# Will this change to a Trainium2 kernel pass its check?

The kernel runs 3 model parts in a row (mamba780, stable3, mt5d) on the 8 cores of one Trainium2 chip. It is written with Tile and Bass and kept as a source tree under src/, which a build step joins into one file. The check builds it, runs it in the instruction-level simulator with the race detector on, and compares the outputs with a reference. The source before the change passes.

## The change

~~~diff
--- a/src/common/stream.py
+++ b/src/common/stream.py
@@ -43,6 +43,8 @@
                     sync.wait_ge(sem, seen[sem.num])
                 seen[sem.num] = seen.get(sem.num, 0) + 16
                 sync.dma_start(out=dst, in_=src, max_dma_last_dim=LONGEST).then_inc(sem, 16)
+    def yielding(self):
+        self.depth = SHALLOW
     def hold(self, tile):
         sync = self.core.nc.sync
         sync.keepalive_nop([sync.lower_ap(tile[:])])
--- a/src/mamba780/outproj.py
+++ b/src/mamba780/outproj.py
@@ -40,7 +40,7 @@
         self.exchange.send(y[:])
         return y0
     def store(self):
-        pool, y0 = self.core.nc.gpsimd, self.y0
-        pool.dma_start(out=self.core.outs[0][:, :], in_=y0[:, : c.D])
-        pool.tensor_copy(y0[:, c.D :], y0[:, : c.TWICE])
+        nc, y0 = self.core.nc, self.y0
+        nc.sync.dma_start(out=self.core.outs[0][:, :], in_=y0[:, : c.D])
+        nc.gpsimd.tensor_copy(y0[:, c.D :], y0[:, : c.TWICE])
 
--- a/src/mt5d/layer.py
+++ b/src/mt5d/layer.py
@@ -1,14 +1,18 @@
 from src.common.exchange import Exchange
 from src.common.types import BF, CORES, F32, P
+from src.common.warm import Warmer
 from src.mt5d import attention, mlp, norm, output
 from src.mt5d import config as c
 from src.mt5d.blocks import SLOTS
 def cross_half(core, w, x, keys, values, heads):
     columns = norm.Columns(core, w, x, 1, 7, "t_hc")
     queries = attention.Queries(core, columns.gained, w.w["cq"], SLOTS, 1, "t_cqps")
+    warm = Warmer(core, 0, "cross")
+    warm.run(4, 128)
     queries.run(3)
     root = columns.root()
     heads.place(lambda: queries.run(SLOTS.count - 3), root)
+    warm.run(4, 128)
     def scores(g, i):
         cols = slice(i * c.PIECE, (i + 1) * c.PIECE)
         return [(heads.block(g, s), keys[:, SLOTS.per_group * g + s, cols]) for s in range(SLOTS.per_group)]
@@ -27,18 +31,17 @@
     core.nc.gpsimd.memset(hidden[:, n:], 0.0)
     rows = core.arena.over("t_wqkv", [c.T, CORES, c.COLS], BF, name="t_everyy")
     by_sender = hidden[:, :n].rearrange("p (r f) -> p r f", r=CORES)
-    exchange = Exchange(core, every_h[:], every_r[:], every_x[:], by_sender, rows[:], far.buffer()[:])
+    exchange = Exchange(core, every_h[:], every_r[:], every_x[:], by_sender, far.buffer()[:], rows[:])
     columns = norm.Columns(core, w, x, 2, 1, "t_hm")
     exchange.send(columns.gained[:].rearrange("p j q -> p (j q)"))
     exchange.send(columns.root()[:])
     exchange.send(x[:].rearrange("p j q -> p (j q)"))
-    hid = mlp.hidden(core, w, every_h, every_r)
-    exchange.send(hid[:].rearrange("p m t -> p (m t)"))
+    far.part()
+    exchange.send(mlp.hidden(core, w, every_h, every_r)[:].rearrange("p m t -> p (m t)"))
     residual = output.residual(core, w, every_x)
     far.part()
+    exchange.send(far.own()[:])
     exchange.send(mlp.down(core, w, hidden, residual)[:])
-    far.part()
-    exchange.send(far.own()[:])
     core.nc.sync.dma_start(out=core.outs[2][:, :], in_=rows[:].rearrange("t r f -> t (r f)"))
     far.store()
 
--- a/src/mt5d/memory.py
+++ b/src/mt5d/memory.py
@@ -1,5 +1,5 @@
 from src.common.matmul import chain
-from src.common.transpose import transpose_blocks
+from src.common.transpose import transpose
 from src.common.types import BF, P
 from src.mt5d import config as c
 def transposed(core, w):
@@ -7,7 +7,8 @@
     out = w.region.tile([P, c.KD, c.MEM], BF, name="t_memt")
     for m in range(c.MB):
         ps = core.arena.bank(2 + m % 2, [P, c.KD, P], BF, name=f"t_memps{m}")
-        transpose_blocks(core, ps, w.mem[:, m, :], range(c.KD))
+        for j in range(c.KD):
+            transpose(core, ps[:, j, :], w.mem[:, m, j :: c.KD])
         (nc.vector.tensor_copy if m % 2 else nc.scalar.copy)(out[:, :, m * P : (m + 1) * P], ps[:])
     return out
 def keys(core, w, memt):
--- a/src/mt5d/output.py
+++ b/src/mt5d/output.py
@@ -5,7 +5,7 @@
 def residual(core, w, every):
     by_block = core.arena.over("t_wcq", [P, c.KD, CORES, c.MINE], F32, name="t_everyxj")
     core.nc.gpsimd.tensor_copy(by_block[:], every[:].rearrange("p r (j q) -> p j r q", q=c.MINE))
-    ps = core.arena.bank(0, [c.T, c.D], name="t_xps")
+    ps = core.arena.bank(2, [c.T, c.D], name="t_xps")
     for j in range(c.KD):
         transpose(core, ps[:, j * P : (j + 1) * P], by_block[:, j, :, :].rearrange("p r q -> p (r q)"))
     out = w.acts.tile([c.T, c.COLS], F32, name="t_xrows")
--- a/src/mt5d/plan.py
+++ b/src/mt5d/plan.py
@@ -31,7 +31,7 @@
         load = self.core.stream.load
         for n in ("ck", "cv"):
             w = self.w[n] = self.region.tile([P, c.KD, c.SLOT], BF, name="t_w" + n)
-            load(w, (w[:], stream.rows_by_block(self._dram(n), P)))
+            load(w, (w[:].rearrange("p j c -> p (j c)"), self._dram(n).rearrange("(p j) c -> p (j c)", p=P)))
     def load_o(self, half):
         if half == 0:
             self.o = stream.Pieces(self.core, self.region, c.KD, c.KD // 2, c.D, "t_wo")
--- a/src/schedule.py
+++ b/src/schedule.py
@@ -1,5 +1,4 @@
 from src.common.consts import Consts
-from src.common.stream import SHALLOW
 from src.common.warm import Warmer
 from src.handover import Handover
 from src.mamba780 import layer as mamba
@@ -81,7 +80,7 @@
     mix.pairs(0, 8, 4, cached)
     sc.chunk()
     cached.load_last()
-    stream.depth = SHALLOW
+    stream.yielding()
     out.load_near()
     sm.row_parts(2, sc.out)
     mix.pairs(8, 8, 6, cached)
@@ -98,7 +97,6 @@
     t.load_memory_weights()
     t.load_o(0)
     t.load_o(1)
-    t.load_cq()
     mix.group_total(2)
     mix.begin(new, new_token.v)
     mix.fold(0, 24)
@@ -112,22 +110,24 @@
     mixes = handover.mixes(mix.finish(40, 48))
     mask = mt5_self.causal(core, t)
     h_self, h_cross = Heads(core, t, PAIRS, "t_qself"), Heads(core, t, SLOTS, "t_qcross")
-    Warmer(core, 7, "mixes").run(12)
+    Warmer(core, 7, "mixes").run(20)
     x2 = handover.near(out, y0)
     memt = mt5_memory.transposed(core, t)
     far = oproj.Far(core, s, mixes, out, y0, x2)
+    stream.hold(x2)
+    t.load_cq()
+    out.load_far()
     h, root, x0 = mt5_norm.first(core, t, x2)
     rows = handover.qkv(mt5_self.project(core, t, h, root))
     handover.source(mt5_memory.keys(core, t, memt), mt5_memory.values(core, t, memt))
     stream.hold(handover.keys)
     t.load_co()
-    out.load_far()
     t.load_gate_up()
     t.load_down()
+    m_out.store()
+    far.store_near()
     Warmer(core, 7, "qkv").run(6)
     xs = mt5_self.run(core, t, rows, x0, mask, h_self)
     xc = mt5.cross_half(core, t, xs, handover.keys, handover.values, h_cross)
-    m_out.store()
-    far.store_near()
     mt5.mlp_half(core, t, xc, far)
 
--- a/src/stable3/oproj.py
+++ b/src/stable3/oproj.py
@@ -34,7 +34,7 @@
         self.every = self.w.late.tile([c.B, CORES, c.FAR], BF, name="s_rest")
         return self.every
     def store_near(self):
-        self.core.nc.gpsimd.dma_start(out=self.core.outs[1][:, : c.X2], in_=self.x2[:].rearrange("p r f -> p (r f)"))
+        self.core.nc.sync.dma_start(out=self.core.outs[1][:, : c.X2], in_=self.x2[:].rearrange("p r f -> p (r f)"))
     def store(self):
         self.core.nc.sync.dma_start(out=self.core.outs[1][:, c.X2 :], in_=self.every[:].rearrange("p r f -> p (r f)"))
 
~~~

## Review

The diff moves far.part() and far.own() in src/mt5d/layer.py, swaps two Exchange arguments, and sends store_near to the sync queue in src/stable3/oproj.py. The question for this read of the whole of oproj.py: which engines do part, own and buffer use, which banks and tiles do they write, and does own depend on the number of part calls?

~~~text
$ cat -n src/stable3/oproj.py | sed -n '1,60p'
1	from concourse import bass
2	from src.common.matmul import chain
3	from src.common.types import BF, CORES, P
4	from src.stable3 import config as c
5	def residual(core, x, first, width):
6	    return core.consts.shift[:], x[:, bass.ds(core.pid * width + first, width)]
7	def head(every, h):
8	    first = h // c.HEADS * c.HEADS * c.B + h % c.HEADS
9	    return every[:, first : first + c.HEADS * (P - 1) + 1 : c.HEADS]
10	def near(core, w, every, out, x):
11	    ps = core.arena.bank(5, [P, c.NEAR], name="s_nearps")
12	    pairs = [residual(core, x, 0, c.NEAR)]
13	    chain(core.nc, ps[:], pairs + [(head(every, h), out.near[:, h, :]) for h in range(c.D // c.E)])
14	    own = w.late.tile([c.B, c.NEAR], BF, name="s_ynear")
15	    core.nc.vector.tensor_copy(own[:], ps[: c.B, :])
16	    return own
17	class Far:
18	    def __init__(self, core, w, every, out, x, x2):
19	        self.core, self.w, self.mixes, self.out, self.x, self.x2 = core, w, every, out, x, x2
20	        self.done, self.heads = 0, c.D // c.E
21	    def part(self):
22	        if self.done == 0:
23	            self.ps = self.core.arena.bank(0, [P, c.FAR], name="s_farps")
24	            lhsT, rhs = residual(self.core, self.x, c.X2, c.FAR)
25	            self.core.nc.tensor.matmul(self.ps[:], lhsT=lhsT, rhs=rhs, start=True, stop=False)
26	        for h in range(self.done, self.done + self.heads // 2):
27	            self.core.nc.tensor.matmul(self.ps[:], lhsT=head(self.mixes, h), rhs=self.out.far[h * 2 // self.heads][:, h % (self.heads // 2), :], start=False, stop=h == self.heads - 1)
28	        self.done += self.heads // 2
29	    def own(self):
30	        own = self.w.late.tile([c.B, c.FAR], BF, name="s_yfar")
31	        self.core.nc.vector.tensor_copy(own[:], self.ps[: c.B, :])
32	        return own
33	    def buffer(self):
34	        self.every = self.w.late.tile([c.B, CORES, c.FAR], BF, name="s_rest")
35	        return self.every
36	    def store_near(self):
37	        self.core.nc.gpsimd.dma_start(out=self.core.outs[1][:, : c.X2], in_=self.x2[:].rearrange("p r f -> p (r f)"))
38	    def store(self):
39	        self.core.nc.sync.dma_start(out=self.core.outs[1][:, c.X2 :], in_=self.every[:].rearrange("p r f -> p (r f)"))
~~~

In oproj.py lines 21 to 32, the first part starts s_farps in bank 0 on the tensor engine, the second stops it, and own copies it on the vector engine. The diff now puts mlp.hidden between the two parts. The question: which places in the whole of src name a bank, and which of them use bank 0 or bank 2 near s_farps and t_xps?

~~~text
$ grep -rnE 'bank\(|banks\(|PSUM|psum' src
src/main.py:32:    with tc.sbuf_pool(name="arena", bufs=1) as sbuf, tc.psum_pool(name="banks", bufs=1) as psum:
src/main.py:33:        core = Core(tc, ins, outs, Arena(sbuf, psum))
src/stable3/norm.py:28:        ps = core.arena.bank(bank, [P, blocks, P], BF, name=f"s_xt{bank}")
src/stable3/values.py:12:        self.total = core.arena.bank(5, [P, c.HEADS, c.B], name="s_lps")
src/stable3/values.py:30:        self.sums = core.arena.bank(0, [P, c.PAIRS, 2, c.HEADS], name="s_ops")
src/stable3/values.py:37:        ps = core.arena.bank(bank, [P, count, parts, c.HEADS], name=f"s_pvps{first}")
src/stable3/tables.py:23:        ps = core.arena.bank(1, [P, c.BLOCKS, c.E], BF, name="s_tableps")
src/stable3/fold.py:18:        self.ps, self.columns = [bank(4 + i, [P, HALF], name=f"s_qkvps{i}") for i in range(2)], bank(0, [P, BLOCKS], name="s_biasps")
src/stable3/fold.py:39:        ps = self.core.arena.bank(PAIRS[self.turn % 2], [P, 2, 512], name=f"s_foldps{k}")
src/stable3/scores.py:12:        ps = core.arena.bank(3 - k % 2, [P, c.HEADS, c.PAIRS, 2], name=f"s_qsps{k}")
src/stable3/scores.py:31:            self.ps = self.core.arena.bank((2, 6, 7)[bank], [P, PAIRS_A_BANK, c.COMBOS, c.HEADS], name=f"s_sps{bank}")
src/stable3/softmax.py:21:        ps = self.core.arena.bank(bank, [c.B, c.HEADS, c.SHI], name=f"s_maxps{g}")
src/stable3/softmax.py:29:        ps = core.arena.bank(bank, [P, GROUP], BF, name=f"s_maxrow{g}")
src/stable3/qkv.py:31:        ps = self.core.arena.bank(2, [c.E, c.HEADS, c.B], BF, name="s_qtps")
src/stable3/oproj.py:11:    ps = core.arena.bank(5, [P, c.NEAR], name="s_nearps")
src/stable3/oproj.py:23:            self.ps = self.core.arena.bank(0, [P, c.FAR], name="s_farps")
src/stable3/keys.py:23:    def _bank(self, b):
src/stable3/keys.py:24:        return self.core.arena.bank(b, [P, PER_BANK, P], BF, name=f"s_kt{self.done}bank{b}")
src/stable3/keys.py:26:        ps = self._bank(bank)
src/mamba780/mix.py:7:    ps = core.arena.bank(6, [P, c.T], name="m_linkps")
src/mamba780/mix.py:14:    ps = core.arena.bank(2, [P, c.VB, P], BF, name="m_valps")
src/mamba780/mix.py:25:    ps = core.arena.bank(3, [P, c.VB, c.T], name="m_mixps")
src/mamba780/mix.py:43:    total = core.arena.bank(2, [P, 1], name="m_sqps")
src/mamba780/inproj.py:10:        ps = a.bank(bank, [P, count, c.T], BF, name=f"m_xt{bank}")
src/mamba780/inproj.py:25:    ps = a.bank(6, [P, c.T], F32, name="m_rps")
src/mamba780/inproj.py:33:        self.ps = core.arena.bank(bank, [P, blocks, c.T], F32, name=name)
src/mamba780/decay.py:8:    ps = core.arena.bank(6, [P, c.HEADS], F32, name="m_dtps")
src/mamba780/decay.py:23:    ps = a.bank(6, [P, c.HEADS], F32, name="m_runps")
src/mamba780/decay.py:29:        ps = a.bank(bank, [P, len(heads), c.T], F32, name=f"m_runb{bank}")
src/mamba780/vectors.py:23:        ps = core.arena.bank(7, [P, c.HEADS, c.KD], BF, name="m_wdtps")
src/mamba780/conv.py:24:    ps = core.arena.bank(bank, [P, len(blocks), c.T], name=f"m_conv{bank}")
src/mamba780/outproj.py:20:            ps = core.arena.bank(4 + b, [P, PER_BANK], name=f"m_yps{b}")
src/mamba780/outproj.py:35:        ps = core.arena.bank(1, [P, c.COLS], name="m_ysum")
src/common/warm.py:6:        self.out = core.arena.bank(bank, [P, COLS], F32, name="warm_" + name)
src/common/arena.py:34:    def __init__(self, sbuf, psum):
src/common/arena.py:35:        self.sbuf, self.psum = sbuf, psum
src/common/arena.py:46:    def bank(self, first, shape, dtype=F32, name=None):
src/common/arena.py:47:        return self.psum.tile(list(shape), dtype, offset=first * BANK, name=name)
src/common/vectors.py:7:    ps = core.arena.bank(bank, [P, n + n % 2], BF, name=name)
src/common/vectors.py:11:    ps = core.arena.bank(bank, [partitions, row.shape[1]], name=name)
(58 lines in all)
~~~

That list was cut at 40 of 58 lines before src/mt5d, so it shows s_farps in bank 0 but not who else of mt5d uses banks 0 and 2. The question for this one: which banks do the tiles of src/mt5d/mlp.py take?

~~~text
$ grep -rnE 'bank\(|Queries\(|Columns\(|acts\.tile|arena\.over|region\.tile|def |bank\b.*=|Warmer' src/mt5d/mlp.py
4:def hidden(core, w, every, root):
5:    nc, t = core.nc, w.acts.tile
8:        ps = parts[n] = core.arena.bank(bank, [P, c.HB, c.T], name="t_ps" + n)
21:def down(core, w, every, residual):
22:    nc, t = core.nc, w.acts.tile
23:    ps = core.arena.bank(6, [P, c.COLS], name="t_yps")
~~~

The question for this one over src/mt5d: which bank number does each mt5d tile take, above all t_xps, the t_hm and t_hc columns, and any in bank 0?

~~~text
$ grep -rnE 'bank\(|Queries\(|Columns\(|arena\.over|Warmer\(' src/mt5d
src/mt5d/selfattn.py:21:    ps = core.arena.bank(4, [c.T, 3, c.COLS], name="t_qkvps")
src/mt5d/selfattn.py:29:    banks = [core.arena.bank(5 + i, [P, c.KD, c.T], BF, name=f"t_qktps{i}") for i in range(2)]
src/mt5d/norm.py:9:    raw = core.arena.bank(6, [P, c.KD, c.T], BF, name="t_xtps")
src/mt5d/norm.py:30:        core, ps = self.core, self.core.arena.bank(self.bank, [P, c.MINE], name=self.name + "ps")
src/mt5d/output.py:6:    by_block = core.arena.over("t_wcq", [P, c.KD, CORES, c.MINE], F32, name="t_everyxj")
src/mt5d/output.py:8:    ps = core.arena.bank(0, [c.T, c.D], name="t_xps")
src/mt5d/layer.py:7:    columns = norm.Columns(core, w, x, 1, 7, "t_hc")
src/mt5d/layer.py:8:    queries = attention.Queries(core, columns.gained, w.w["cq"], SLOTS, 1, "t_cqps")
src/mt5d/layer.py:28:    rows = core.arena.over("t_wqkv", [c.T, CORES, c.COLS], BF, name="t_everyy")
src/mt5d/layer.py:31:    columns = norm.Columns(core, w, x, 2, 1, "t_hm")
src/mt5d/mlp.py:8:        ps = parts[n] = core.arena.bank(bank, [P, c.HB, c.T], name="t_ps" + n)
src/mt5d/mlp.py:23:    ps = core.arena.bank(6, [P, c.COLS], name="t_yps")
src/mt5d/memory.py:9:        ps = core.arena.bank(2 + m % 2, [P, c.KD, P], BF, name=f"t_memps{m}")
src/mt5d/memory.py:17:        ps = core.arena.bank(3 + i, [c.SLOT, c.PIECE], name=f"t_ckps{i}")
src/mt5d/memory.py:23:    ps = core.arena.bank(2, [P, c.MB, c.SLOT], name="t_cvps")
src/mt5d/attention.py:9:        self.ps = core.arena.bank(bank, [P, blocks.count, c.MINE], name=name)
src/mt5d/attention.py:29:            ps = core.arena.bank(self.score_banks[g], [c.ROWS, self.pieces, 512 if self.pieces > 1 else width], name=f"{name}s{g}")
src/mt5d/attention.py:34:        out_ps = core.arena.bank(self.out_bank, [P, blocks.count, 2 * c.MINE], name=name + "o")
src/mt5d/attention.py:37:            tp = core.arena.bank(self.tp_bank + g, [size, parts, c.ROWS], BF, name=f"{name}tp{g}")
src/mt5d/attention.py:43:                total = core.arena.bank(self.sum_bank[0], [P, c.ROWS], name=f"{name}total{g}")
src/mt5d/attention.py:56:    ps = core.arena.bank(bank, [P, c.KD, c.MINE], name=name + "ps")
~~~

The two lists show t_xps in bank 0 before the change, s_farps in bank 0, t_hmps in bank 1 and t_yps in bank 6, while mlp.py line 8 takes its banks from a loop whose numbers they did not show. The question for mlp.py: which banks does hidden take, and do they meet s_farps in bank 0, which is now open across hidden?

~~~text
$ cat -n src/mt5d/mlp.py | sed -n '1,40p'
1	from src.common.matmul import chain
2	from src.common.types import ACT, ALU, BF, CORES, F32, P
3	from src.mt5d import config as c
4	def hidden(core, w, every, root):
5	    nc, t = core.nc, w.acts.tile
6	    parts = {}
7	    for bank, n in ((4, "gate"), (5, "up")):
8	        ps = parts[n] = core.arena.bank(bank, [P, c.HB, c.T], name="t_ps" + n)
9	        for m in range(c.HB):
10	            dst = ps[:, m, :].rearrange("p (r q) -> p r q", q=c.MINE)
11	            chain(nc, dst, [(w.w[n][:, j, m * P : (m + 1) * P], every[:, :, j * c.MINE : (j + 1) * c.MINE]) for j in range(c.KD)])
12	    spread = root[:].rearrange("p r q -> p (r q)").unsqueeze(1).to_broadcast([P, c.HB, c.T])
13	    scaled = {}
14	    for n in ("gate", "up"):
15	        scaled[n] = t([P, c.HB, c.T], F32, name="t_" + n)
16	        nc.vector.tensor_tensor(scaled[n][:], parts[n][:], spread, op=ALU.mult)
17	    nc.scalar.activation(scaled["gate"][:], scaled["gate"][:], ACT.Gelu_apprx_tanh)
18	    out = t([P, c.HB, c.T], BF, name="t_hid")
19	    nc.vector.tensor_tensor(out[:], scaled["gate"][:], scaled["up"][:], op=ALU.mult)
20	    return out
21	def down(core, w, every, residual):
22	    nc, t = core.nc, w.acts.tile
23	    ps = core.arena.bank(6, [P, c.COLS], name="t_yps")
24	    chain(nc, ps[:], [(every[:, k * c.T : k * c.T + P], w.w["down"][:, k, :]) for k in range(CORES * c.HB)])
25	    y = t([c.T, c.COLS], BF, name="t_y")
26	    nc.vector.tensor_tensor(y[:], ps[: c.T, :], residual[:], op=ALU.add)
27	    return y
~~~

mlp.py line 7 answers it: hidden takes banks 4 and 5 and line 23 takes bank 6, not bank 0. From the diff hunk on src/mt5d/layer.py and the attention.py list, the open hazard is the new warm_cross tile in bank 0 and the swapped exchange order. The question for layer.py: which banks do scores, out and sums of the cross half take, and which regions hold every_h, every_r, every_x and hidden?

~~~text
$ cat -n src/mt5d/layer.py | sed -n '1,46p'
1	from src.common.exchange import Exchange
2	from src.common.types import BF, CORES, F32, P
3	from src.mt5d import attention, mlp, norm, output
4	from src.mt5d import config as c
5	from src.mt5d.blocks import SLOTS
6	def cross_half(core, w, x, keys, values, heads):
7	    columns = norm.Columns(core, w, x, 1, 7, "t_hc")
8	    queries = attention.Queries(core, columns.gained, w.w["cq"], SLOTS, 1, "t_cqps")
9	    queries.run(3)
10	    root = columns.root()
11	    heads.place(lambda: queries.run(SLOTS.count - 3), root)
12	    def scores(g, i):
13	        cols = slice(i * c.PIECE, (i + 1) * c.PIECE)
14	        return [(heads.block(g, s), keys[:, SLOTS.per_group * g + s, cols]) for s in range(SLOTS.per_group)]
15	    def value(i, b):
16	        first = b * c.MB * c.SLOT + i * c.SLOT
17	        return values[:, first : first + P]
18	    mixed = attention.Attention(core, w, heads, c.MB, P, ((3, 5), 1, 7, 0), "t_ca").run(scores, value)
19	    weight = lambda j, m: w.w["co"][:, j * c.D + m * P : j * c.D + (m + 1) * P]
20	    return attention.add_projection(core, w, x, mixed, weight, SLOTS, 3, "t_x2")
21	def mlp_half(core, w, x, far):
22	    t, n = w.acts.tile, CORES * c.HB * c.T
23	    every_h = t([P, CORES, c.KD * c.MINE], BF, name="t_everyh")
24	    every_r = t([P, CORES, c.MINE], F32, name="t_everyr")
25	    every_x = t([P, CORES, c.KD * c.MINE], F32, name="t_everyx")
26	    hidden = t([P, n + c.PAD], BF, name="t_everyhid")
27	    core.nc.gpsimd.memset(hidden[:, n:], 0.0)
28	    rows = core.arena.over("t_wqkv", [c.T, CORES, c.COLS], BF, name="t_everyy")
29	    by_sender = hidden[:, :n].rearrange("p (r f) -> p r f", r=CORES)
30	    exchange = Exchange(core, every_h[:], every_r[:], every_x[:], by_sender, rows[:], far.buffer()[:])
31	    columns = norm.Columns(core, w, x, 2, 1, "t_hm")
32	    exchange.send(columns.gained[:].rearrange("p j q -> p (j q)"))
33	    exchange.send(columns.root()[:])
34	    exchange.send(x[:].rearrange("p j q -> p (j q)"))
35	    hid = mlp.hidden(core, w, every_h, every_r)
36	    exchange.send(hid[:].rearrange("p m t -> p (m t)"))
37	    residual = output.residual(core, w, every_x)
38	    far.part()
39	    exchange.send(mlp.down(core, w, hidden, residual)[:])
40	    far.part()
41	    exchange.send(far.own()[:])
42	    core.nc.sync.dma_start(out=core.outs[2][:, :], in_=rows[:].rearrange("t r f -> t (r f)"))
43	    far.store()
~~~

layer.py line 18 passes banks (3, 5), 1, 7 and 0 to the attention, and line 20 passes 3; the sends of lines 32 to 41 follow the list of line 30, and the diff swaps the last pair in both. It also shows the landing tiles of lines 23 to 28 but not what guards a peer's write into them. The question for src/common/exchange.py, named in line 1: who increments, who waits, and what makes the landing memory of rows and s_rest free before a peer writes?

~~~text
$ cat -n src/common/exchange.py | sed -n '1,70p'
1	from src.common.types import CORES
2	GROUP = [list(range(CORES))]
3	TO_ALL = "R p f -> S p R f"
4	BY_RECEIVER = "R p (S f) -> S p R f"
5	class Exchange:
6	    def __init__(self, core, *outs, stream=None):
7	        self.outs = outs
8	        self.scope = core.tc.collective(replica_groups=GROUP, shared_outs=list(outs), sems=len(outs), stream=stream)
9	        self.cc = self.scope.__enter__()
10	        self.sent = 0
11	    def send(self, *sources, patterns=None, alone=False):
12	        cc, first = self.cc, self.sent
13	        self.sent += len(sources)
14	        outs, sems = self.outs[first : self.sent], cc.sems[first : self.sent]
15	        patterns = patterns or [TO_ALL] * len(sources)
16	        incs = []
17	        for dst, src, sem, pattern in zip(outs, sources, sems, patterns):
18	            form = {"rearrange" if pattern == BY_RECEIVER else "repeat": pattern}
19	            incs.append(cc.remote_dma_broadcast_einops(dst, src, remote_sem=sem, **form))
20	        for dst, sem, inc in zip(outs, sems, incs):
21	            cc.wait_inc(sem, inc, acquire=[dst], block_collective=alone)
22	        if self.sent == len(self.outs):
23	            self.scope.__exit__(None, None, None)
24	def gather(core, dst, src, pattern=TO_ALL, stream=None):
25	    Exchange(core, dst, stream=stream).send(src, patterns=[pattern])
~~~

exchange.py answers it: line 8 opens one scope with every landing tile and one semaphore per tile, lines 14 and 21 pair them in send order, so the swap stays matched; what its entry waits for is in the library and open. From the grep, arena.py lines 46 and 47 give banks a fixed offset. The question for arena.py: how are region tiles and over placed, and can moving load_cq and load_far change offsets?

~~~text
$ cat -n src/common/arena.py | sed -n '1,60p'
1	from src.common.types import BF, BYTES, F32
2	BANK = 2048
3	SBUF_PLAN = {
4	    "kt": (0, 71_680),
5	    "vc": (71_680, 51_200),
6	    "vlast": (0, 10_240),
7	    "l1": (71_680, 51_200),
8	    "wqkv": (122_880, 38_496),
9	    "so": (122_880, 20_480),
10	    "l2b": (143_360, 17_920),
11	    "mw": (161_376, 33_952),
12	    "l2": (161_376, 33_952),
13	    "keep": (195_328, 17_248),
14	    "tw": (10_240, 61_440),
15	    "tm": (71_680, 51_200),
16	    "l3": (161_376, 33_952),
17	}
18	def size_of(shape, dtype):
19	    need = BYTES[dtype]
20	    for n in shape[1:]:
21	        need *= n
22	    return -(-need // 32) * 32
23	class Region:
24	    def __init__(self, arena, name):
25	        self.arena, self.name = arena, name
26	        self.at, self.size = SBUF_PLAN[name]
27	        self.end = self.at + self.size
28	    def tile(self, shape, dtype=BF, name=None):
29	        need = size_of(shape, dtype)
30	        assert self.at + need <= self.end, f"region {self.name} is full at {name}: {need} > {self.end - self.at}"
31	        offset, self.at = self.at, self.at + need
32	        return self.arena.place(offset, shape, dtype, name)
33	class Arena:
34	    def __init__(self, sbuf, psum):
35	        self.sbuf, self.psum = sbuf, psum
36	        self.places = {}
37	    def region(self, name):
38	        return Region(self, name)
39	    def place(self, offset, shape, dtype, name):
40	        self.places[name] = (offset, size_of(shape, dtype))
41	        return self.sbuf.tile(list(shape), dtype, offset=offset, name=name)
42	    def over(self, old, shape, dtype=BF, name=None):
43	        at, size = self.places[old]
44	        assert size_of(shape, dtype) <= size, f"{name} does not fit over {old}"
45	        return self.place(at, shape, dtype, name)
46	    def bank(self, first, shape, dtype=F32, name=None):
47	        return self.psum.tile(list(shape), dtype, offset=first * BANK, name=name)
~~~

arena.py lines 28 to 32 answer it: a region hands out offsets in call order, so moved calls can shift tiles, and lines 42 to 45 reuse the recorded offset of a named tile. The diff moves load_cq from just behind load_o to behind memory.transposed. The question for src/mt5d/plan.py: which region and place do t_wcq, t_wo, ck, cv, co and t_memt take, and whose bytes lie beneath?

~~~text
$ cat -n src/mt5d/plan.py | sed -n '1,70p'
1	from src.common import stream, vectors
2	from src.common.types import BF, CORES, F32, P
3	from src.mt5d import config as c
4	class Gains:
5	    def __init__(self, core):
6	        self.rows = core.consts.keep.tile([3 * c.KD, P], BF, name="t_rows")
7	        for i, n in enumerate(("g_a", "g_c", "g_m")):
8	            stream.small(core, self.rows[i * c.KD : (i + 1) * c.KD, :], vectors.rows_of(core.ins["mt5d_" + n]), "gpsimd")
9	    def columns(self, core):
10	        ps = vectors.columns(core, self.rows, 1, "t_rowps")
11	        outs = [core.consts.keep.tile([P, 3, c.KD], dtype, name=n) for dtype, n in ((BF, "t_gains"), (F32, "t_gains32"))]
12	        for out in outs:
13	            core.nc.vector.tensor_copy(out[:].rearrange("p i j -> p (i j)"), ps[:])
14	        return outs
15	class Weights:
16	    def __init__(self, core, gains, mem_side):
17	        self.core = core
18	        self.region, self.mem_side = core.arena.region("tw"), mem_side
19	        self.acts = core.arena.region("l3")
20	        self.w = {}
21	        self.gains, self.gains32 = gains
22	    def load_qkv(self):
23	        w = self.w["qkv"] = self.region.tile([P, 3, c.KD, c.COLS], BF, name="t_wqkv")
24	        parts = [(w[:, i, :, :], stream.rows_by_block(self._dram(n), P)) for i, n in enumerate("qkv")]
25	        self.core.stream.load(w, *parts)
26	    def load_memory(self):
27	        load = self.core.stream.load
28	        self.mem = self.region.tile([P, c.MB, c.D], BF, name="t_mem")
29	        load(self.mem, (self.mem[:], self.core.ins["mt5d_mem"].rearrange("(p m) d -> p m d", m=c.MB)))
30	    def load_memory_weights(self):
31	        load = self.core.stream.load
32	        for n in ("ck", "cv"):
33	            w = self.w[n] = self.region.tile([P, c.KD, c.SLOT], BF, name="t_w" + n)
34	            load(w, (w[:], stream.rows_by_block(self._dram(n), P)))
35	    def load_o(self, half):
36	        if half == 0:
37	            self.o = stream.Pieces(self.core, self.region, c.KD, c.KD // 2, c.D, "t_wo")
38	        self.o.load(self._dram("o"), first=half, last=half + 1)
39	    def load_co(self):
40	        w = self.w["co"] = self.region.tile([c.SLOT, CORES * c.D], BF, name="t_wco")
41	        self.core.stream.load(w, (w[:].rearrange("p (j c) -> p j c", j=CORES), stream.rows_by_block(self._dram("co"), c.SLOT)))
42	    def load_cq(self):
43	        size = c.KD * c.D
44	        w = self.w["cq"] = self.region.tile([P, size + c.PAD], BF, name="t_wcq")
45	        self.core.nc.gpsimd.memset(w[:, size:], 0.0)
46	        self.core.stream.load(w, (w[:, :size].rearrange("p (j c) -> p j c", j=c.KD), stream.rows_by_block(self._dram("cq"), P)))
47	    def load_gate_up(self):
48	        load = self.core.stream.load
49	        for n in ("gate", "up"):
50	            w = self.w[n] = self.region.tile([P, c.KD, c.HID], BF, name="t_w" + n)
51	            load(w, (w[:], stream.rows_by_block(self._dram(n), P)))
52	    def load_down(self):
53	        load = self.core.stream.load
54	        w = self.w["down"] = self.region.tile([P, CORES * c.HB, c.COLS], BF, name="t_wdown")
55	        load(w, (w[:], stream.rows_by_block(self._dram("down"), P)))
56	    def _dram(self, n):
57	        return self.core.ins["mt5d_w_" + n][:, :]
~~~

plan.py answers it: t_wqkv to t_wdown come from region tw, bytes 10,240 to 71,680, and acts are l3; its line 23 is t_wqkv and line 44 t_wcq; memory.transposed takes t_memt from w.region, now ahead of t_wcq. Which bytes lie beneath stays open. The question for the whole of src: which region do out.load_far, late and the handover tiles use, and who reads depth?

~~~text
$ grep -rnE 'region\(|late\.tile|def load_far|def load_near|Pieces\(|over\(|mem_side\.|depth|def yielding|def transpose|def run\(self, *(n|count|[a-z]+,)|LONGEST' src
src/stable3/norm.py:22:def transposed(core, w, xn):
src/stable3/values.py:8:        nc, t, parts = core.nc, w.late.tile, len(c.PARTS)
src/stable3/values.py:14:        self.folded = core.arena.over("s_qspread", [P, c.PAIRS, parts, c.HEADS], BF, name="s_pv")
src/stable3/values.py:21:        core, nc, t, parts = self.core, self.core.nc, self.w.late.tile, len(c.PARTS)
src/stable3/plan.py:9:        region = core.arena.region("wqkv")
src/stable3/plan.py:10:        self.small = core.arena.region("l2")
src/stable3/plan.py:11:        self.late = core.arena.region("l2b")
src/stable3/plan.py:58:        self.core, self.at = core, core.arena.region("kt").at
src/stable3/plan.py:66:    def transposed_chunk(self, i):
src/stable3/plan.py:71:        region = core.arena.region("vc")
src/stable3/plan.py:75:        region = self.core.arena.region("vlast")
src/stable3/plan.py:88:        region = core.arena.region("so")
src/stable3/plan.py:96:    def load_near(self):
src/stable3/plan.py:98:    def load_far(self):
src/stable3/oproj.py:14:    own = w.late.tile([c.B, c.NEAR], BF, name="s_ynear")
src/stable3/oproj.py:30:        own = self.w.late.tile([c.B, c.FAR], BF, name="s_yfar")
src/stable3/oproj.py:34:        self.every = self.w.late.tile([c.B, CORES, c.FAR], BF, name="s_rest")
src/handover.py:11:        self.every = w.late.tile([s.E, self.size + s.PAD], BF, name="s_every")
src/handover.py:16:        tm = self.mem_side = core.arena.region("tm")
src/mamba780/inproj.py:6:def transposed_input(core, w, g_a):
src/mamba780/inproj.py:35:    def run(self, count=c.KD):
src/mamba780/plan.py:8:        mw, acts = core.arena.region("mw"), core.arena.region("l1")
src/mamba780/plan.py:13:        self.w_u = stream.Pieces(core, mw, c.KD, 4, c.VAL, "m_wu")
src/mamba780/plan.py:14:        self.w_pg = stream.Pieces(core, mw, c.KD, 6, c.PG, "m_wpg")
src/mamba780/plan.py:15:        self.w_z = stream.Pieces(core, mw, c.KD, 4, c.VAL, "m_wz")
src/schedule.py:84:    stream.depth = SHALLOW
src/schedule.py:89:    handover = Handover(core, s)
src/common/transpose.py:1:def transpose(core, out, in_):
src/common/transpose.py:5:def transpose_blocks(core, out, src, blocks):
src/common/warm.py:7:    def run(self, times, cols=COLS):
src/common/arena.py:37:    def region(self, name):
src/common/arena.py:42:    def over(self, old, shape, dtype=BF, name=None):
src/common/stream.py:6:LONGEST = 2560
src/common/stream.py:27:        self.next, self.depth = 0, DEPTH
src/common/stream.py:32:            sem = self.sems[self.next % self.depth]
src/common/stream.py:41:                sem = self.sems[(first + i) % self.depth]
src/common/stream.py:45:                sync.dma_start(out=dst, in_=src, max_dma_last_dim=LONGEST).then_inc(sem, 16)
src/common/consts.py:7:        nc, keep = core.nc, core.arena.region("keep")
src/mt5d/output.py:6:    by_block = core.arena.over("t_wcq", [P, c.KD, CORES, c.MINE], F32, name="t_everyxj")
src/mt5d/layer.py:28:    rows = core.arena.over("t_wqkv", [c.T, CORES, c.COLS], BF, name="t_everyy")
(48 lines in all)
~~~

The grep answers it in part: stable3/plan.py lines 71 to 88 and handover.py line 16 name regions vc, vlast, so and tm, late is l2b by stable3/plan.py line 11, and depth is read in stream.py lines 32 and 41 and set in schedule.py line 84. The question for stream.py: can yielding, the changed ck and cv loads or stores on sync disturb the counts of the load semaphores?

~~~text
$ cat -n src/common/stream.py | sed -n '1,70p'
1	from concourse import bass
2	from src.common.types import BF, BYTES, P
3	DEPTH = 12
4	SHALLOW = 5
5	PIECE = 170_000
6	LONGEST = 2560
7	def rows_by_block(src, width):
8	    return src.rearrange("(j p) c -> p j c", p=width)
9	def columns(src, core, first, step, width):
10	    return src[:, bass.ds(core.sync_pid * step + first, width)]
11	def small(core, dst, src, engine="scalar"):
12	    return getattr(core.nc, engine).dma_start(out=dst, in_=src)
13	def pieces(dst, src):
14	    size = dst.shape[0] * BYTES[dst.dtype]
15	    for n in dst.shape[1:]:
16	        size *= n
17	    blocks = dst.shape[1] if len(dst.shape) > 2 else 1
18	    parts = min(blocks, -(-size // PIECE))
19	    if parts == 1:
20	        return [(dst, src)]
21	    rows = [slice(blocks * i // parts, blocks * (i + 1) // parts) for i in range(parts)]
22	    return [(dst[:, r, :], src[:, r, :]) for r in rows]
23	class Stream:
24	    def __init__(self, core):
25	        self.core = core
26	        self.sems = [core.tc.alloc_semaphore(f"stream{i}") for i in range(DEPTH)]
27	        self.next, self.depth = 0, DEPTH
28	    def load(self, tile, *loads):
29	        todo = [piece for dst, src in loads for piece in pieces(dst, src)]
30	        done, count = {}, {}
31	        for _ in todo:
32	            sem = self.sems[self.next % self.depth]
33	            self.next += 1
34	            count[sem.num] = count.get(sem.num, 0) + 16
35	            done[sem.num] = sem
36	        values = {(sem, count[num]): [tile] for num, sem in done.items()}
37	        sync, seen = self.core.nc.sync, {}
38	        with self.core.tc.tile_critical(done=values):
39	            first = self.next - len(todo)
40	            for i, (dst, src) in enumerate(todo):
41	                sem = self.sems[(first + i) % self.depth]
42	                if seen.get(sem.num):
43	                    sync.wait_ge(sem, seen[sem.num])
44	                seen[sem.num] = seen.get(sem.num, 0) + 16
45	                sync.dma_start(out=dst, in_=src, max_dma_last_dim=LONGEST).then_inc(sem, 16)
46	    def hold(self, tile):
47	        sync = self.core.nc.sync
48	        sync.keepalive_nop([sync.lower_ap(tile[:])])
49	class Pieces:
50	    def __init__(self, core, region, blocks, per_tile, cols, name):
51	        self.core, self.per_tile = core, per_tile
52	        self.tiles = [region.tile([P, per_tile, cols], BF, name=f"{name}{i}") for i in range(blocks // per_tile)]
53	    def load(self, src, first=0, last=None, beside=None):
54	        for i, tile in list(enumerate(self.tiles))[first:last]:
55	            rows = rows_by_block(src[i * self.per_tile * P : (i + 1) * self.per_tile * P, :], P)
56	            if beside:
57	                small(self.core, tile[:], rows, beside)
58	            else:
59	                self.core.stream.load(tile, (tile[:], rows))
60	    def block(self, k, first, last):
61	        return self.tiles[k // self.per_tile][:, k % self.per_tile, first:last]
~~~

stream.py answers it in part: stores carry none of its semaphores, lines 13 to 22 make one piece of a two-dimensional ck or cv, and lines 42 to 44 wait within one load. Reuse by a later load rests on line 38, and the diff moves load_cq and out.load_far. The question for the library pages: what does a tile_critical do when its done semaphore still serves an earlier load?

~~~text
$ grep -rnE 'tile_critical|done=|critical.*(sem|clear)|(sem|clear).*critical' docs
(library or docs, not printed)
~~~

The Tile page, 02-tile.md lines 140 to 149, answers it in part: done values count from a section's entry, so sections may share a semaphore. The bodies of transpose.py and warm.py, the schedule around the moves and the collective's library code were not read; they stay open. The question for the check: does any of them spoil a result that the lines read otherwise support?

## Verdict

1. Banks: s_farps (bank 0, oproj.py 21-32) now stays open across mlp.hidden and the residual. hidden uses banks 4 and 5, down bank 6 (mlp.py 7, 23), and t_hmps bank 1. t_xps formerly used banks 0 and 1 before s_farps; it moves to banks 2 and 3. That closes the clash. warm_cross takes bank 0 earlier, before the attention is built; its body is open but likely harmless.
2. Exchange: landing tiles, semaphores and sends pair by position (exchange.py 14-21). Arguments and sends are swapped alike, so s_rest gets far.own and rows gets down. One scope covers both landing tiles; its library entry was not read.
3. Memory: regions hand out offsets in call order (arena.py 28-32). t_memt and t_wcq change places in tw with the same total; over looks t_wcq up by name. Tile likely orders the overlaps. The place of out.load_far was not read through.
4. Values: ck and cv now put row p*KD+j at partition p, block j; memt takes columns j::KD, the same permutation of the contraction. The sums should agree; transpose's body is open.
5. Stream: yielding sets the same depth (stream.py 27-41). Stores on sync carry no stream semaphore. Shared semaphores count from section entry per the Tile page. The sync hold on x2 waits for earlier work, so a cycle is unlikely.
6. The bank clash weighs most, and the move to bank 2 closes it.

Forecast: passes.

## The check

~~~text
tile_stack_mamba780_stable3_mt5d.py: 45 modules, 1783 lines
Relative error of output 0 in the simulator: 4.538e-03
Relative error of output 1 in the simulator: 5.551e-03
Relative error of output 2 in the simulator: 8.191e-03
1 passed
~~~

## What the pass rests on

The check answers that nothing left open spoils the result: it passed with three errors below 1e-2. The choice to test is line 8 of src/mt5d/output.py, bank 2 for t_xps while s_farps holds bank 0. The question for the Tile page: what happens when a tile is placed over one that is used again later, a deadlock at the build or a bad read?

~~~text
$ grep -rnE 'offset=|overlap|tile slot|released? (it|when|by|after|before)|use.*after.*release' docs/trainium-docs/programming-models/02-tile.md
(library or docs, not printed)
~~~

Line 48 of 02-tile.md answers it: a tile placed with offset= gets its first write only after the last use of every tile that was written before it on the same bytes, so the transposes would wait for own of s_farps. Whether that cycles depends on whether later matmuls can overtake. The question for the same page: does the scheduler keep traced order on an engine, and what of a cycle?

~~~text
$ grep -rnE '[Ii]nstruction order|traced order|out of order|program order|deadlock|reorder|priorit' docs/trainium-docs/programming-models/02-tile.md
(library or docs, not printed)
~~~

Line 110 of 02-tile.md answers the first half: under the default scheduler an idle engine takes the ready instruction of best priority, usually but not always the first traced; line 557 says a manual schedule keeps the written order of its region on each engine it lists, and what a cycle gives was not shown. The question for src: does the kernel trace its engines under a manual schedule?

~~~text
$ grep -rnE 'manual_schedule|engines=|TileContext|scheduler|priority|instruction_order' src
src/main.py:35:        with tc.manual_schedule():
src/stable3/keys.py:19:    def pump(self, units, engines="vavav", banks=BEFORE):
~~~

src/main.py line 35 answers it: the kernel is traced inside tc.manual_schedule() without a list of engines. Which engines that covers, and how a cycle ends, rests on the library. The question for the Tile page: what does a manual schedule without a list cover, and what is printed when the written order cannot go on?

~~~text
$ grep -rnE 'manual_schedule|[Mm]anual schedule' docs/trainium-docs/programming-models/02-tile.md
(library or docs, not printed)
~~~

Line 184 of 02-tile.md answers it: inside such a region, without a list, all engines issue in written order; the text printed for a cycle was not shown. The second half of s_farps is then behind the t_xps transposes of output.py lines 8 to 10. The question for the run: does the kernel still build when t_xps returns to bank 0?

Bank 2 for t_xps keeps residual's transposes off the bytes of s_farps, which the first far.part opens in bank 0 before mlp.hidden. In bank 0, the first write of t_xps must wait for the last use of s_farps, the vector copy in far.own. That copy needs the second far.part, whose matmuls stand behind the transposes in the written order of the tensor engine, kept by tc.manual_schedule in src/main.py line 35. The cycle should end in a deadlock at the build.

~~~diff
--- a/src/mt5d/output.py
+++ b/src/mt5d/output.py
@@ -5,7 +5,7 @@
 def residual(core, w, every):
     by_block = core.arena.over("t_wcq", [P, c.KD, CORES, c.MINE], F32, name="t_everyxj")
     core.nc.gpsimd.tensor_copy(by_block[:], every[:].rearrange("p r (j q) -> p j r q", q=c.MINE))
-    ps = core.arena.bank(2, [c.T, c.D], name="t_xps")
+    ps = core.arena.bank(0, [c.T, c.D], name="t_xps")
     for j in range(c.KD):
         transpose(core, ps[:, j * P : (j + 1) * P], by_block[:, j, :, :].rearrange("p r q -> p (r q)"))
     out = w.acts.tile([c.T, c.COLS], F32, name="t_xrows")
~~~

Likely a deadlock at the build: Tile's scheduler should report the t_xps transposes or its tile slot waiting for s_farps to be released, and the simulator should never run.

~~~text
tile_stack_mamba780_stable3_mt5d.py: 45 modules, 1783 lines
E   concourse.bass_interp.DeadlockException: Deadlock detected!
E   Tile t_xps_3075 (needed by I-3076, InstMatmult from src/common/transpose.py:4) is waiting for a slot of tag 'offset=0 bytes=4096 bufs=1 align_bytes=32' of pool 'banks' (bufs=1); live tiles on the bytes of that tag's free slots: s_farps_3020.
E   If tiles on the same bytes must be live at the same time, give one of them other bytes, for example with offset= or a larger ring window.
Core 0 deadlocked waiting for tile slot t_xps_3075 (space=PSUM, bytes=524288, tag=Some("offset=0 bytes=4096 bufs=1 align_bytes=32_banks_98")) in I-3076
(cores stuck: [0]; every core's waits and its program are in check.log)
1 failed
~~~

## Why

In src/mt5d/layer.py the change writes the first far.part before mlp.hidden and output.residual and the second behind them, so s_farps in bank 0 is open when residual transposes into t_xps. src/mt5d/output.py moves t_xps to bank 2, off those bytes. With only that line put back to bank 0, the build deadlocked: a transpose waited for the slot of t_xps, with s_farps live on its bytes. That far.own's copy of s_farps needs the second far.part, written behind the transposes under tc.manual_schedule, follows from the source. The runs do not isolate the exchange order, the moved loads and stores or the permutation. To carry away: residual before both far.part calls passed with t_xps in bank 0, where s_farps also lies; residual between them deadlocked there and passed with t_xps in bank 2.

Read before the verdict: src/stable3/oproj.py:1-60, src/mt5d/mlp.py:1-40, src/mt5d/layer.py:1-46, src/common/exchange.py:1-70, src/common/arena.py:1-60, src/mt5d/plan.py:1-70, src/common/stream.py:1-70.
